# Will this change to a Trainium2 kernel pass its check?

The kernel runs 3 model parts in a row (ditl, santa, persimmon) on the 8 cores of one Trainium2 chip. It is written with Tile and Bass and kept as a source tree under src/, which a build step joins into one file. The check builds it, runs it in the instruction-level simulator with the race detector on, and compares the outputs with a reference. The source before the change passes.

## The change

~~~diff
--- a/src/santa/layer.py
+++ b/src/santa/layer.py
@@ -91,10 +91,8 @@
         ffn.up(env, m, 1, 3, env.b_up)
         env.stream.pause()
         out.add_bias(env, m, 0, 4)
-def down(env, cc, slot, g, nb, i, between=None, then=None):
+def down(env, cc, slot, g, nb, i, between=None):
     part, = ffn.down(env, env.santa, g, nb, i, between)
-    if then:
-        then(env)
     owners(cc, slot, getattr(env.santa, f"z{nb}"), part)
     env.stream.sent(part)
 def owners(cc, slot, z, part):
@@ -125,7 +123,7 @@
     ready = []
     def total(slot, g, nbs, b, stats=None):
         return lambda s: ready.extend(sends(env, slot, g, nbs, ffn.add_up(env, m, s, g, nbs, b, stats)))
-    with tc.collective(replica_groups=ALL, shared_outs=[c.hp[:], c.hs[:], c.xr[:], env.y1[1][:, :, :, :], m.z0[:]], sems=8) as cc:
+    with tc.collective(replica_groups=ALL, shared_outs=[c.hp[:], c.hs[:], c.xr[:], env.y1[1][:, :, :, :]], sems=8) as cc:
         ffn.up(env, m, 0, 1, env.b_up, {1: total((2, 6), 1, (1, 3), 7, c.work)})
         stream.pause()
         ditl.store(env, 5)
@@ -133,8 +131,8 @@
         ffn.up(env, m, 0, 2, env.b_up, {0: persimmon.level(env), 1: persimmon.norm(env)})
         stream.pause()
         persimmon.share(env, cc, 0, 7)
+        persimmon.share_rows(env, cc, 4)
         exchange.to_core_0(env, cc, *env.later, *ready)
-        persimmon.share_rows(env, cc, 4)
         ffn.up(env, m, 0, 3, env.b_up)
         stream.pause()
         stream.behind(c.h, c.hp)
@@ -142,12 +140,15 @@
         persimmon.load_output(env)
         store(env, 1, 0)
         store(env, 1, 2)
-        down(env, cc, 3, 0, 0, 0, persimmon.project(env), persimmon.rotate)
+        part, = ffn.down(env, m, 0, 0, 0, persimmon.project(env))
+        persimmon.rotate(env)
+    landing = [m.z0[:], m.z1[:], m.z2[:], m.z3a[:], m.z3b[:], c.mixes[:], c.ys[:], env.y1[0][:, :, :, :]]
+    with tc.collective(replica_groups=ALL, shared_outs=landing, sems=12) as cc:
+        ready.clear()
+        owners(cc, 3, m.z0, part)
+        stream.sent(part)
         store(env, 1, 1)
         store(env, 1, 3)
-    landing = [m.z1[:], m.z2[:], m.z3a[:], m.z3b[:], c.mixes[:], c.ys[:], env.y1[0][:, :, :, :]]
-    with tc.collective(replica_groups=ALL, shared_outs=landing, sems=11) as cc:
-        ready.clear()
         def steps(*fs):
             def f(s, t):
                 for g in fs:
@@ -158,11 +159,12 @@
             ready.clear()
         down(env, cc, 0, 0, 2, 1, persimmon.score(env))
         persimmon.base(env)
-        down(env, cc, 1, 0, 1, 2, steps({2: total((4, 5), 0, (0, 2), 4)}, persimmon.weigh(env)))
-        send()
+        down(env, cc, 1, 0, 1, 2, persimmon.weigh(env))
+        ffn.down(env, m, 0, 3, 3, steps(persimmon.collect(env), {0: total((4, 5), 0, (0, 2), 4), 2: total((6,), 0, (1,), 5)}), last=True)
+        early, ready[:] = ready[:2], ready[2:]
+        exchange.to_core_0(env, cc, *early)
         for nb in (0, 2):
             store(env, 0, nb)
-        ffn.down(env, m, 0, 3, 3, steps(persimmon.collect(env), {2: total((6,), 0, (1,), 5)}), last=True)
         owners(cc, 2, m.z3a, m.part03a)
         persimmon.mix(env, cc, 3)
         owners(cc, 8, m.z3b, m.part03b)
~~~

## Review

The diff moves z0's owners exchange, store(1,1), store(1,3) and share_rows in src/santa/layer.py. What does the unchanged file look like up to line 80?

~~~text
$ cat -n src/santa/layer.py | sed -n '1,80p'
1	from src.common import exchange, warm
2	from src.common.section import section
3	from src.common.types import ALL
4	from src.ditl import layer as ditl
5	from src.persimmon import layer as persimmon
6	from src.persimmon import weights as persimmon_weights
7	from src.santa import attention, ffn, fold, ln, out, plan, qkv, weights
8	def load(env):
9	    env.santa = env.arena.table("b", plan.TABLE)
10	    env.pack_b = fold.load(env, env.santa)
11	    out.build(env, env.santa)
12	    env.stream.pause()
13	    persimmon_weights.keys(env, (1, 2))
14	def early(env):
15	    nc, m = env.nc, env.santa
16	    env.pack_b.turn(nc, env.arena.bank(3), env.consts.ident)
17	    fold.bias(env, m)
18	def give(cc, slot, m, g, i):
19	    nb = out.ORDER[i]
20	    zs = [getattr(m, f"zo{g}{n}")[:] for n in out.ORDER[i - 1 : i + 1]] if i % 2 else None
21	    exchange.scatter(cc, slot + i // 2, getattr(m, f"zo{g}{nb}")[:], getattr(m, f"po{g}{nb}")[:], "R (S i) t f -> S (R i) t f", i=16, wait=i % 2 == 1, acquire=zs)
22	def attention_half(env):
23	    tc, m, x, c = env.tc, env.santa, env.ditl.y, env.consts
24	    landing = [m.xs0[:], m.xs1[:], m.kvs[:]] + [getattr(m, f"zo1{n}")[:] for n in range(4)]
25	    with tc.collective(replica_groups=ALL, shared_outs=landing, sems=5) as cc:
26	        warm.up(env, 2, 7)
27	        ln.first(env, m, x)
28	        exchange.gather(cc, 0, m.xs1[:], m.xt1[:], "R p k i -> S p R k i")
29	        env.pack_b.out(env.nc, m.cols[:], "b_q", "b_m")
30	        fold.bias_out(env, m)
31	        qkv.keys_values(env, m)
32	        exchange.settle(env, m.xt1)
33	        exchange.gather(cc, 1, m.kvs[:], m.kv[:], "R p k t -> S p R k t")
34	        exchange.settle(env, m.kv)
35	        exchange.gather(cc, 2, m.xs0[:], m.xt0[:], "R p k i -> S p R k i")
36	        out.load(env, m)
37	        persimmon.load(env)
38	        env.stream.behind(m.xt0, m.kv)
39	        weights.out(env)
40	        persimmon_weights.keys(env, (0,))
41	        persimmon.turn_keys(env, range(4, 12), 0)
42	        warm.up(env, 12, 3, 1)
43	        qkv.later(env, m)
44	        attention.run(env, m, out.Products(env, m, 1, (1, 3, 5)))
45	        for i in range(4):
46	            give(cc, 3, m, 1, i)
47	        env.stream.behind(*(getattr(m, f"po1{n}") for n in range(4)))
48	        weights.down(env, (0,))
49	    at = {name: env.pack_b.at[name][0] for name in env.pack_b.at}
50	    env.b_up, gains = at["b_up"], (at["g_m"], at["b_m"])
51	    landing = [getattr(m, f"zo0{n}")[:] for n in range(4)] + [m.h2s1a[:], m.h2s1b[:], m.h2s0[:], env.y0_all[:, :, :]]
52	    with tc.collective(replica_groups=ALL, shared_outs=landing, sems=6) as cc:
53	        rest, one, two = out.Products(env, m, 0, (6, 7)), ln.Second(env, m, 1, c.power3), ln.Second(env, m, 0, c.power4)
54	        out.sums(env, m, 1, 0, x, 1)
55	        with section(env, "b_ln2", 0) as s:
56	            out.add(env, m, s, 1, 1, x)
57	            one.spread(s)
58	            turns = iter((2, 2, 2, 0))
59	            one.level(s, lambda: rest.run(s, next(turns), dve=False))
60	            env.nc.tensor.wait_ge(s.dve.sem, s.dve.n)
61	            one.turn(s, gains)
62	            s.free(s.dve, *env.arena.banks(0))
63	            s.free(s.act, m.cols, *env.arena.banks(2))
64	            rest.free_own(s)
65	        exchange.gather(cc, 2, m.h2s1a[:], m.h21a[:], "R p k i -> S p R k i")
66	        exchange.settle(env, m.h21a)
67	        exchange.gather(cc, 5, m.h2s1b[:], m.h21b[:], "R p k i -> S p R k i")
68	        out.products(env, rest, 6, 1, (4, 5, 6, 7))
69	        persimmon.coefficients(env)
70	        persimmon.turn_keys(env, range(4), 0, (0, 1))
71	        out.add_bias(env, m, 1, 2, hold_pool=True)
72	        for i in range(4):
73	            give(cc, 0, m, 0, i)
74	        env.stream.behind(*(getattr(m, f"po0{n}") for n in range(4)))
75	        weights.down(env, range(1, 4))
76	        warm.up(env, 8, 7, 0)
77	        ffn.up_first(env, m, env.b_up)
78	        env.stream.pause()
79	        out.sums(env, m, 0, 0, x, 0)
80	        ditl.finish(env, cc, 4)
~~~

What do down and up in src/santa/ffn.py call at each step, and which sections, banks and waits do they hold?

~~~text
$ cat -n src/santa/ffn.py | sed -n '1,80p'
1	from src.common.groups import Groups
2	from src.common.section import section
3	from src.common.types import ACT, ADD
4	from src.santa import config as cfg
5	FIRST, SECOND = [*range(0, 5), *range(8, 13)], [*range(5, 8), *range(13, 16)]
6	def moving(m, g, k):
7	    if not g:
8	        return m.h2s0[:, :, k, :]
9	    return m.h2s1a[:, :, FIRST.index(k), :] if k in FIRST else m.h2s1b[:, :, SECOND.index(k), :]
10	def tokens(m, g):
11	    return (m.h2s1a, m.h2s1b) if g else (m.h2s0,)
12	def w_up(env):
13	    return [env.stream.get(f"b_up{j}") for j in range(4)]
14	def weights(env, n, k):
15	    return w_up(env)[k // 4][:, k % 4, n * 128 : (n + 1) * 128]
16	def up_first(env, m, bias):
17	    nc, a = env.nc, env.arena
18	    with section(env, "b_up1", 0) as s:
19	        for ks in (FIRST, SECOND):
20	            for n in range(4):
21	                for k in ks:
22	                    last = nc.tensor.matmul(a.bank(4 + n)[:, 0:384], weights(env, n, k), moving(m, 1, k), start=k == FIRST[0], stop=k == SECOND[-1])
23	                if ks is SECOND:
24	                    nc.scalar.wait_ge(s.pe.sem, s.pe.up(last))
25	                    s.act.up(gelu(env, m, s, 1, n, a.bank(4 + n), bias))
26	                    s.free(s.act, *a.banks(4 + n))
27	                    if n % 2:
28	                        s.free(s.act, getattr(m, f"hid1{n // 2}"))
29	        env.stream.go(nc.tensor)
30	        s.free(s.pe, m.h2s1a, m.h2s1b, *w_up(env))
31	        s.free(s.act, m.cols)
32	def gelu(env, m, s, g, n, bank, bias):
33	    out = getattr(m, f"hid{g}{n // 2}")[:, n % 2, :].rearrange("p (t s i) -> p s t i", t=3, s=8)
34	    return env.nc.scalar.activation(out, bank[:, 0:384].rearrange("p (s t i) -> p s t i", s=8, t=3), ACT.Gelu_apprx_tanh, bias=m.cols[:, bias + n : bias + n + 1])
35	def up(env, m, g, part, bias, steps={}):
36	    nc, a = env.nc, env.arena
37	    with section(env, f"b_up{g}{part}", part % 2) as s:
38	        groups = Groups(env, s, (4, 5))
39	        for n in (2 * part, 2 * part + 1):
40	            if n % 2 in steps:
41	                steps[n % 2](s)
42	            def matmuls(bank):
43	                for k in range(cfg.KT):
44	                    last = nc.tensor.matmul(bank[:, 0:384], weights(env, n, k), moving(m, g, k), start=k == 0, stop=k == cfg.KT - 1)
45	                return last
46	            groups.run(matmuls, (nc.scalar, s.act, lambda bank: [gelu(env, m, s, g, n, bank, bias)]))
47	            s.free(s.act, a.psum[4 + n % 2])
48	        if g == 0 and part == 3:
49	            nc.scalar.preload_act_table(ACT.Exp)
50	        env.stream.go(nc.tensor)
51	        s.free(s.pe, *tokens(m, g), *w_up(env))
52	        s.free(s.act, getattr(m, f"hid{g}{part}"), m.cols)
53	def down(env, m, g, nb, i, between=None, last=False):
54	    nc, a, hids = env.nc, env.arena, [getattr(m, f"hid{g}{i}") for i in range(4)]
55	    parts = [m.part03a, m.part03b] if last else [getattr(m, f"part{g}{nb % (4, 3)[g]}")]
56	    ws = [env.stream.get(f"b_down{j}") for j in range(4)]
57	    with section(env, f"b_down{g}{nb}", i % 2) as s:
58	        groups = Groups(env, s, (6, 7) if i % 2 == 0 else (7, 6))
59	        for t in range(3):
60	            part, at = (m.part03b, 0) if last and t == 2 else (parts[0], t)
61	            def matmuls(bank):
62	                for k in range(cfg.HID):
63	                    last = nc.tensor.matmul(bank, hids[k // 2][:, k % 2, t * 128 : (t + 1) * 128], ws[k // 2][:, k % 2, nb * 512 : (nb + 1) * 512], start=k == 0, stop=k == cfg.HID - 1)
64	                    if between and k == 3:
65	                        between(s, t - 0.5)
66	                return last
67	            groups.run(matmuls, (nc.scalar, s.act, lambda bank: [nc.scalar.copy(part[:, at, :], bank)]))
68	            s.free(s.act, a.psum[groups.banks[t % 2]])
69	            if at == part.shape[1] - 1:
70	                s.free(s.act, part)
71	            if between:
72	                between(s, t)
73	        env.stream.go(nc.tensor)
74	        s.free(s.pe, *hids, *ws)
75	    return parts
76	def add_up(env, m, s, g, nbs, b, stats=None, go=False):
77	    nc, a, pair = env.nc, env.arena, nbs[0] % 2
78	    fold, ps, cols = env.consts.fold[:].rearrange("p t f -> p (t f)"), a.bank(b), slice(512 * pair, 512 * pair + 512)
79	    zs, y, x1 = [getattr(m, f"z{nb}") for nb in nbs], (m.ya, m.yb)[pair] if g else getattr(m, f"yo{nbs[0]}"), (m.x10, m.x11)[g]
80	    rows = slice(0, 128) if len(nbs) == 2 else slice(64 * (nbs[0] // 2), 64 * (nbs[0] // 2) + 64)
~~~

The owners call moves z0 between collectives. What waits and semaphores does the exchange helper file set for scatter and to_core_0?

~~~text
$ cat -n src/common/exchange.py | sed -n '1,80p'
1	from contextlib import contextmanager
2	from concourse import mybir
3	from concourse.replica_groups import get_cc_xor_peer_info
4	from src.common.types import CORES
5	class Due:
6	    total = {}
7	def _land(cc, slot, inc, wait, acquire, sources=()):
8	    key = (id(cc), slot)
9	    Due.total[key] = Due.total.get(key, 0) + inc
10	    if wait:
11	        cc.wait_inc(cc.sems[slot], Due.total.pop(key), acquire=acquire if isinstance(acquire, list) else [acquire], acquire_for_writing=list(sources))
12	def gather(cc, slot, dst, src, pattern, wait=True, acquire=None):
13	    inc = cc.remote_dma_broadcast_einops(dst, src, remote_sem=cc.sems[slot], repeat=pattern)
14	    _land(cc, slot, inc, wait, dst if acquire is None else acquire)
15	def scatter(cc, slot, dst, src, pattern, wait=True, acquire=None, **sizes):
16	    inc = cc.remote_dma_broadcast_einops(dst, src, remote_sem=cc.sems[slot], rearrange=pattern, sizes=sizes or None)
17	    _land(cc, slot, inc, wait, dst if acquire is None else acquire)
18	def settle(env, source):
19	    pool = env.nc.gpsimd
20	    with env.tc.tile_critical(name="settle", done={(env.settled, 1): [source[:]]}):
21	        pool.clobber_nop([pool.lower_ap(source[:])])
22	        pool.nop().then_inc(env.settled, 1)
23	def to_core_0(env, cc, *sends):
24	    for arm in env.tc.SwitchCoreId([mybir.EngineType.Pool], n=128):
25	        rank = arm.logical % CORES
26	        peers = [get_cc_xor_peer_info(arm.logical - rank + r, r, node_id_4=arm.node_id_4) for r in range(CORES)]
27	        to = peers[rank]
28	        for slot, dst, src, whole in sends:
29	            cc.remote_dma(dst[rank], src, remote_sem=cc.sems[slot], pid=to.peer_pid, routing_id=to.peer_routing_id, dma_engine_mask=to.peer_dma_mask)
30	            if rank == 0:
31	                cc.wait_inc(cc.sems[slot], sum(p.peer_dma_mask.bit_count() for p in peers), acquire=[whole])
32	def to_partner(env, cc, slot, dst, src):
33	    for arm in env.tc.SwitchCoreId([mybir.EngineType.Pool], n=128):
34	        to = get_cc_xor_peer_info(arm.logical, 1, node_id_4=arm.node_id_4)
35	        cc.remote_dma(dst, src, remote_sem=cc.sems[slot], pid=to.peer_pid, routing_id=to.peer_routing_id, dma_engine_mask=to.peer_dma_mask)
36	        cc.wait_inc(cc.sems[slot], to.peer_dma_mask.bit_count(), acquire=[dst])
37	def from_core_7(env, cc, slot, dst, src):
38	    for arm in env.tc.SwitchCoreId([mybir.EngineType.Pool], n=128):
39	        rank = arm.logical % CORES
40	        peers = [get_cc_xor_peer_info(arm.logical - rank + 7, 7 ^ r, node_id_4=arm.node_id_4) for r in range(CORES)]
41	        far = peers[0].peer_dma_mask
42	        for r, to in enumerate(peers if rank == 7 else ()):
43	            mask = far if to.peer_dma_mask == far else to.peer_dma_mask ^ far
44	            cc.remote_dma(dst, src(r), remote_sem=cc.sems[slot], pid=to.peer_pid, routing_id=to.peer_routing_id, dma_engine_mask=mask)
45	        cc.wait_inc(cc.sems[slot], far.bit_count(), acquire=[dst])
46	@contextmanager
47	def on_core_0(env):
48	    with env.tc.If(env.pid == 0):
49	        yield
~~~

The Persimmon steps run inside both collectives. What do project, rotate, score, base, weigh, collect and mix call, and at which steps?

~~~text
$ cat -n src/persimmon/layer.py | sed -n '1,80p'
1	from src.common import consts, exchange
2	from src.persimmon import keys, ln, out, plan, prepare, proj, scores, softmax, values, weights
3	from src.persimmon import rotate as turns
4	def load(env):
5	    m = env.persimmon = env.arena.table("c", plan.TABLE)
6	    prepare.load(env, m)
7	def coefficients(env):
8	    for t in (env.santa.ya, env.santa.yb, env.persimmon.work):
9	        env.nc.gpsimd.memset(t[:], 1.0)
10	    prepare.coefficients(env, env.persimmon)
11	    consts.ready_pool(env)
12	def turn_keys(env, ns, which, banks=(6, 7, 4, 5)):
13	    keys.turn(env, env.persimmon, ns, which, banks)
14	def load_projection(env, i):
15	    weights.projection(env, i)
16	def load_values(env, js):
17	    weights.values(env, js)
18	def load_output(env):
19	    weights.out(env)
20	def level(env):
21	    m = env.santa
22	    return lambda s: ln.level(env, env.persimmon, s, (m.ya, m.yb), m.pairs32)
23	def norm(env):
24	    return lambda s: ln.run(env, env.persimmon, s)
25	def share(env, cc, slot, slot2):
26	    m = env.persimmon
27	    exchange.scatter(cc, slot, m.hp[:], m.h[:].rearrange("p k t -> p (k t)"), "R (S i) f -> S (R i) f", i=16)
28	    exchange.gather(cc, slot2, m.hs[:].rearrange("p k t -> p (k t)"), m.hp[112:128, :], "R i f -> S (R i) f")
29	def share_rows(env, cc, slot):
30	    m, ys = env.persimmon, (env.santa.ya, env.santa.yb)
31	    exchange.from_core_7(env, cc, slot, m.xr[:], lambda r: ys[r // 2 % 2][64 * (r // 4) : 64 * (r // 4) + 48, (r % 2) * 256 : (r % 2 + 1) * 256])
32	def base(env):
33	    out.base(env, env.persimmon)
34	def project(env):
35	    return lambda s, t: proj.run(env, env.persimmon, s) if t == 0 else None
36	def rotate(env):
37	    turns.run(env, env.persimmon)
38	def score(env):
39	    m, placed = env.persimmon, []
40	    def step(s, t):
41	        if t == 0.5:
42	            placed.append(turns.place(env, m, s))
43	            s.free(s.act, m.qm)
44	        if t == 1:
45	            placed.pop()()
46	            for j in range(3):
47	                scores.part(env, m, s, j)
48	            scores.free(env, m, s, 0, 2)
49	            env.nc.vector.wait_ge(s.dve.sem, s.dve.n)
50	            softmax.maxima(env, m, s)
51	    return step
52	def weigh(env):
53	    m, spread = env.persimmon, []
54	    def step(s, t):
55	        if t == 0:
56	            softmax.exponents(env, m, s)
57	            spread.append(softmax.spread(env, m, s))
58	        if t == 1.5:
59	            values.sums(env, m, s, spread.pop())
60	    return step
61	def collect(env):
62	    m = env.persimmon
63	    def step(s, t):
64	        if t in (-0.5, 0, 0.5):
65	            values.part(env, m, s, int(2 * t) + 1)
66	        if t == 0.5:
67	            values.weighted(env, m, s)
68	        if t == 1:
69	            values.mixes(env, m, s)
70	    return step
71	def mix(env, cc, slot):
72	    exchange.gather(cc, slot, env.persimmon.mixes[:], env.persimmon.mix[:], "R p k t -> S p R k t")
73	def output(env, slot):
74	    m = env.persimmon
75	    out.run(env, m)
76	    return slot, [m.ys[:, r, :] for r in range(8)], m.y[:], m.ys[:]
77	def finish(env):
78	    with exchange.on_core_0(env):
79	        env.nc.sync.dma_start(out=env.outs[2][:, :], in_=env.persimmon.ys[:].rearrange("p r f -> p (r f)"))
~~~

The helper lines show slots are per collective and that down's step callbacks run at half steps. Hazard: z0 or part00 may share bytes with another landing tile. Where does the Santa plan place z0, part00 and yo0?

~~~text
$ cat -n src/santa/plan.py | sed -n '1,80p'
1	from src.common.types import BF16, F32, KB
2	A = 4 * KB
3	T = A + 196 * KB
4	SLOTS = [A + (100 + 8 * i) * KB for i in range(12)]
5	TABLE = {
6	    "wf": ([128, 8, 512], BF16, A + 44 * KB),
7	    "ga": ([128, 2, 2, 8], BF16, A + 58 * KB + 512),
8	    "ga32": ([128, 2, 2, 8], F32, A + 58 * KB + 576),
9	    "fold": ([128, 2, 256], F32, A + 59 * KB),
10	    "rows": ([44, 128], BF16, A + 43 * KB),
11	    "cols": ([128, 44], F32, T + 6688),
12	    "bias": ([128, 4], F32, T + 6880),
13	    "work": ([128, 64], F32, A + 8 * KB),
14	    "brow": ([128, 1024], BF16, A),
15	    "xn": ([128, 1024], BF16, A + 6 * KB),
16	    **{f"xt{g}": ([128, 8, 48], BF16, A + 40 * KB + 768 * g) for g in range(2)},
17	    "xs0": ([128, 8, 8, 48], BF16, A + 12 * KB),
18	    "xs1": ([128, 8, 8, 48], BF16, A + 18 * KB),
19	    "kv": ([128, 2, 96], BF16, A + 42 * KB),
20	    "kvs": ([128, 8, 2, 96], BF16, A + 64 * KB),
21	    "q": ([128, 2, 768], BF16, A + 28 * KB),
22	    "kt": ([128, 768], BF16, A + 31 * KB),
23	    "vt": ([128, 768], BF16, A + 32 * KB + 512),
24	    "v": ([128, 6, 128], BF16, A + 34 * KB),
25	    "p": ([128, 3, 768], BF16, A + 18 * KB),
26	    "pt": ([128, 2, 768], BF16, A + 24 * KB),
27	    "mixq": ([128, 2, 128], BF16, A + 67 * KB),
28	    "nm": ([128, 12], F32, A + 67 * KB + 512),
29	    "sums": ([128, 12], F32, A + 67 * KB + 576),
30	    "rec": ([128, 12], F32, A + 67 * KB + 640),
31	    "mix0": ([128, 2, 384], BF16, A + 3 * KB + 512),
32	    "mix1": ([128, 2, 384], BF16, A + 2 * KB),
33	    "pairs32": ([128, 128], F32, A + 27 * KB),
34	    "pairs16": ([128, 128], BF16, A + 27 * KB + 512),
35	    "zeros": ([1, 128], BF16, A + 27 * KB + 768),
36	    **{f"po1{i}": ([128, 3, 512], BF16, SLOTS[5 + i // 2] + i % 2 * 3 * KB) for i in range(4)},
37	    **{f"po0{i}": ([128, 3, 512], BF16, A + (18, 21, 28, 31)[i] * KB) for i in range(4)},
38	    **{f"zo{g}{i}": ([128, 3, 512], BF16, SLOTS[8 + 2 * g + i // 2] + i % 2 * 3 * KB) for g in range(2) for i in range(4)},
39	    "x11": ([128, 1024], F32, A + 12 * KB),
40	    "x10": ([128, 1024], F32, A + 16 * KB),
41	    "xn21": ([128, 1024], BF16, A + 36 * KB),
42	    "xn20": ([128, 1024], BF16, A + 2 * KB),
43	    "h21a": ([128, 10, 48], BF16, A + 24 * KB),
44	    "h21b": ([128, 6, 48], BF16, A + 24 * KB + 960),
45	    "h20": ([128, 16, 48], BF16, A + 25 * KB + 512),
46	    "h2s1a": ([128, 8, 10, 48], BF16, A + 40 * KB),
47	    "h2s1b": ([128, 8, 6, 48], BF16, A + 47 * KB + 512),
48	    "h2s0": ([128, 8, 16, 48], BF16, A + 52 * KB),
49	    **{f"hid{g}{i}": ([128, 2, 384], BF16, A + (28 + 6 * g) * KB + 1536 * i) for g in range(2) for i in range(4)},
50	    **{f"part1{i}": ([128, 3, 512], BF16, (A + 20 * KB, SLOTS[11], SLOTS[11] + 3 * KB)[i]) for i in range(3)},
51	    **{f"part0{i}": ([128, 3, 512], BF16, A + (52 + 3 * i) * KB) for i in range(3)},
52	    **{f"z{i}": ([128, 3, 512], BF16, A + (64 + 3 * i) * KB) for i in range(4)},
53	    **{f"{n}{ab}": ([128, 2 - i, 512], BF16, A + (at + 2 * i) * KB) for n, at in (("part03", 61), ("z3", 73)) for i, ab in enumerate("ab")},
54	    "ya": ([128, 512], BF16, A + 5 * KB),
55	    "yb": ([128, 512], BF16, A + 6 * KB),
56	    **{f"yo{i}": ([128, 512], BF16, A + (24 + i) * KB) for i in range(4)},
57	}
~~~

The sections order work by parity and by tile release. What does section in src/common/section.py publish on free?

~~~text
$ cat -n src/common/section.py | sed -n '1,80p'
1	from contextlib import contextmanager
2	ENGINES = ("pe", "act", "dve", "pool", "sp")
3	class Count:
4	    def __init__(self, sem):
5	        self.sem, self.n = sem, 0
6	    def up(self, inst, by=1):
7	        inst.then_inc(self.sem, by)
8	        self.n += by
9	        return self.n
10	class Section:
11	    def __init__(self, sems, done):
12	        self.done = done
13	        for name, sem in zip(ENGINES, sems):
14	            setattr(self, name, Count(sem))
15	    def free(self, count, *tensors, at=None):
16	        self.done.setdefault((count.sem, count.n if at is None else at), []).extend(t[:] for t in tensors)
17	@contextmanager
18	def section(env, name, which=0):
19	    done = {}
20	    s = Section(env.sems[which], done)
21	    with env.tc.tile_critical(name=name, done=done):
22	        yield s
23	        for e in ENGINES:
24	            c = getattr(s, e)
25	            if c.n:
26	                done.setdefault((c.sem, c.n), [])
~~~

The plan puts z0 at A+64 KB and part00 at A+52 KB. New hazard: owners of z0 and persimmon.mix share slot 3 in one collective. Where does lib/ define the increment waits and collective?

~~~text
$ grep -rnE 'def (wait_inc|collective|remote_dma|remote_dma_broadcast_einops|SwitchCoreId|tile_critical)\b|wait_inc' lib/concourse
(library or docs, not printed)
~~~

What does docs/ state on wait_inc, shared_outs and collective?

~~~text
$ grep -rnE 'wait_inc|shared_outs|collective\(' docs
(library or docs, not printed)
~~~

In lib/concourse/tile.py the wait_inc body sits at line 727. How does it treat an earlier total on the same semaphore, and does the marker itself execute anything?

~~~text
$ cat -n lib/concourse/tile.py | sed -n '727,806p'
(library or docs, not printed)
~~~

On a collective's own slot and without block_collective the wait_inc marker itself executes nothing; z0's reader waits for the arrivals, and mixes' increments on slot 3 could meet it. Where does tile.py treat the semaphore ring and a second use of a slot?

~~~text
$ grep -rnE '_announced|_refuse_a_slot|ring of|max_sems|collective_sems|n_collective|num_collective' lib/concourse/tile.py
(library or docs, not printed)
~~~

docs/trainium-docs/programming-models/02-tile.md line 120 says a section's entry may wait for earlier wait_inc marks. When does that hold, and which option changes it?

~~~text
$ cat -n docs/trainium-docs/programming-models/02-tile.md | sed -n '112,136p'
(library or docs, not printed)
~~~

lib/concourse/tile.py line 2337 starts the collective ring text. How many slots does it want for separately awaited sets?

~~~text
$ cat -n lib/concourse/tile.py | sed -n '2335,2400p'
(library or docs, not printed)
~~~

Line 120 has the entry wait only without done=, and src/common/section.py line 21 passes done=. lib/concourse/tile.py lines 2361 to 2363 want one slot per separately awaited set.

## Verdict

1. The z0 scatter moves into the second block_0 collective and keeps slot 3; persimmon.mix(env, cc, 3) gathers mixes on slot 3 there too. Before, two collectives separated these slots.
2. exchange.py lines 7-17 announce each set by wait_inc on the collective's own slots without block_collective, so the marker itself executes nothing (tile.py 737-751); the readers wait. z0's reader is add_up, now inside down 3 at t=0. Counts accumulate.
3. A fast core needs z0 and z2 at itself before its mixes: in the last ffn.down their sum is at t=0 and the mixes are at t=1. That proves every core sent them, not that z0 arrived at a third core or was awaited there. Its mixes increments can reach that core's slot 3 and make up the count for z0. Sections have done= (section.py 21), so the entry of down 2 or 1 need not wait for z0.
4. Placement: z0 is A+64 to 67 KB, part00 A+52 to 55, yo0 A+24; they are disjoint.
5. Banks: down uses 6 and 7, the sums of the second block_0 collective 4 and 5.
6. share_rows before to_core_0 keeps one Pool order on every core. Deadlock is likely absent; ring size and the detector's rule were not read and stay open. The slot 3 race weighs most.

Forecast: semaphore race.

## The check

~~~text
tile_stack_ditl_santa_persimmon.py: 50 modules, 2149 lines
E   concourse.bass_interp.WorkerRaceCondition: Worker process crashed during simulation: 1 (exit code 1), 3 (exit code 1), 4 (exit code 1), 5 (exit code 1), 6 (exit code 1), 7 (exit code 1), 8 (exit code 1)
E   Worker 1 raised bass_rust.SemaphoreRace: core 4 (I-6269) increments semaphore 143:collective_9_88 from 18 to 20 and is ordered neither after PE (I-16276)'s wait for it >= 16 nor after core 5 (I-5532) (incremented it to 2), core 4 (I-5532) (incremented it to 4), core 6 (I-5532) (incremented it to 6), core 2 (I-5532) (incremented it to 8), core 3 (I-5532) (incremented it to 10), core 0 (I-5532) (incremented it to 12), core 7 (I-5532) (incremented it to 14), core 1 (I-5532) (incremented it to 16), which that wait counted: on hardware it may land first and be what that wait saw instead.
E   (The other workers' errors are in this exception's `raised`, and on stderr.)
1 failed
~~~

## Finding the cause

The check did report a semaphore race: 16 counted by PE's wait, then core 4 raising 16 + 2 = 18 to 20 on collective_9_88. Which slot numbers do the changed lines of src/santa/layer.py give, and is 11 free?

~~~text
$ grep -rnE 'cc, |total\(|total_last|output\(env|sems=|owners' src/santa/layer.py
18:def give(cc, slot, m, g, i):
21:    exchange.scatter(cc, slot + i // 2, getattr(m, f"zo{g}{nb}")[:], getattr(m, f"po{g}{nb}")[:], "R (S i) t f -> S (R i) t f", i=16, wait=i % 2 == 1, acquire=zs)
25:    with tc.collective(replica_groups=ALL, shared_outs=landing, sems=5) as cc:
28:        exchange.gather(cc, 0, m.xs1[:], m.xt1[:], "R p k i -> S p R k i")
33:        exchange.gather(cc, 1, m.kvs[:], m.kv[:], "R p k t -> S p R k t")
35:        exchange.gather(cc, 2, m.xs0[:], m.xt0[:], "R p k i -> S p R k i")
46:            give(cc, 3, m, 1, i)
52:    with tc.collective(replica_groups=ALL, shared_outs=landing, sems=6) as cc:
65:        exchange.gather(cc, 2, m.h2s1a[:], m.h21a[:], "R p k i -> S p R k i")
67:        exchange.gather(cc, 5, m.h2s1b[:], m.h21b[:], "R p k i -> S p R k i")
73:            give(cc, 0, m, 0, i)
80:        ditl.finish(env, cc, 4)
90:        exchange.gather(cc, 3, m.h2s0[:], m.h20[:], "R p k i -> S p R k i")
94:def down(env, cc, slot, g, nb, i, between=None):
96:    owners(cc, slot, getattr(env.santa, f"z{nb}"), part)
98:def owners(cc, slot, z, part):
99:    exchange.scatter(cc, slot, z[:], part[:], "R (S i) t f -> S (R i) t f", i=16)
111:    with tc.collective(replica_groups=ALL, shared_outs=[m.z0[:], m.z1[:], m.z2[:], m.z3[:]], sems=4) as cc:
113:            down(env, cc, i, 1, nb, i)
124:    def total(slot, g, nbs, b, stats=None):
126:    with tc.collective(replica_groups=ALL, shared_outs=[c.hp[:], c.hs[:], c.xr[:], env.y1[1][:, :, :, :]], sems=8) as cc:
127:        ffn.up(env, m, 0, 1, env.b_up, {1: total((2, 6), 1, (1, 3), 7, c.work)})
133:        persimmon.share(env, cc, 0, 7)
134:        persimmon.share_rows(env, cc, 4)
135:        exchange.to_core_0(env, cc, *env.later, *ready)
140:        persimmon.load_output(env)
146:    with tc.collective(replica_groups=ALL, shared_outs=landing, sems=12) as cc:
148:        owners(cc, 3, m.z0, part)
158:            exchange.to_core_0(env, cc, *ready)
160:        down(env, cc, 0, 0, 2, 1, persimmon.score(env))
162:        down(env, cc, 1, 0, 1, 2, persimmon.weigh(env))
163:        ffn.down(env, m, 0, 3, 3, steps(persimmon.collect(env), {0: total((4, 5), 0, (0, 2), 4), 2: total((6,), 0, (1,), 5)}), last=True)
165:        exchange.to_core_0(env, cc, *early)
168:        owners(cc, 2, m.z3a, m.part03a)
169:        persimmon.mix(env, cc, 3)
170:        owners(cc, 8, m.z3b, m.part03b)
173:        total_last(env, ready, 9, (0, 1), m.z3a, m.yo3, first, 4)
175:        ready.append(persimmon.output(env, 7))
176:        total_last(env, ready, 10, (2,), m.z3b, m.yo2, second, 5)
183:def total_last(env, ready, slot, ts, z, y, rows, b):
~~~

The message names the instructions only by number. Does check.log tie I-6269, I-5532 or I-16276 to source lines?

~~~text
$ grep -rnE 'I-6269|I-5532|I-16276|layer\.py|exchange\.py|ffn\.py' check.log
31:bass_rust.SemaphoreRace: core 4 (I-6269) increments semaphore 143:collective_9_88 from 18 to 20 and is ordered neither after PE's earlier waits for it nor after every update those waits counted: on hardware it may be what one of them saw instead.
47:bass_rust.SemaphoreRace: core 3 (I-6269) increments semaphore 143:collective_9_88 from 18 to 20 and is ordered neither after PE's earlier waits for it nor after every update those waits counted: on hardware it may be what one of them saw instead.
63:bass_rust.SemaphoreRace: core 3 (I-6269) increments semaphore 143:collective_9_88 from 18 to 20 and is ordered neither after PE's earlier waits for it nor after every update those waits counted: on hardware it may be what one of them saw instead.
79:bass_rust.SemaphoreRace: core 3 (I-6269) increments semaphore 143:collective_9_88 from 18 to 20 and is ordered neither after PE's earlier waits for it nor after every update those waits counted: on hardware it may be what one of them saw instead.
95:bass_rust.SemaphoreRace: core 4 (I-6269) increments semaphore 143:collective_9_88 from 18 to 20 and is ordered neither after PE (I-16276)'s wait for it >= 16 nor after core 5 (I-5532) (incremented it to 2), core 4 (I-5532) (incremented it to 4), core 6 (I-5532) (incremented it to 6), core 2 (I-5532) (incremented it 
111:bass_rust.SemaphoreRace: core 3 (I-6269) increments semaphore 143:collective_9_88 from 18 to 20 and is ordered neither after PE's earlier waits for it nor after every update those waits counted: on hardware it may be what one of them saw instead.
127:bass_rust.SemaphoreRace: core 3 (I-6269) increments semaphore 143:collective_9_88 from 18 to 20 and is ordered neither after PE's earlier waits for it nor after every update those waits counted: on hardware it may be what one of them saw instead.
142:E   Worker 1 raised bass_rust.SemaphoreRace: core 4 (I-6269) increments semaphore 143:collective_9_88 from 18 to 20 and is ordered neither after PE (I-16276)'s wait for it >= 16 nor after core 5 (I-5532) (incremented it to 2), core 4 (I-5532) (incremented it to 4), core 6 (I-5532) (incremented it to 6), core 2 (I-5
~~~

Line 146 takes 12 slots; the printed lines use 0 to 10 and 3 twice (lines 148 and 169), so 11 is free. check.log ties no source line to I-5532 or I-6269. Does the kernel pass with z0 on its own slot?

The message names collective_9_88: eight increments of 2 from I-5532, one per core, make the 16 that PE (I-16276) waits for; I-6269 of core 4 then raises it from 18 to 20 with no order after that wait. In src/santa/layer.py line 148 scatters z0 on slot 3, and line 169 gathers mixes on slot 3 of the same collective, so I-5532 is likely the z0 send and I-6269 the mixes send. PE waits for z0 before the fold matmuls of add_up. As far as these sets go, a core can send mixes once its own z0 and z2 are in, while another core still awaits a slower core's z0; the count of 16 cannot tell the two sets apart. The change set it off by moving the z0 send into this collective with its old slot number.

~~~diff
--- a/src/santa/layer.py
+++ b/src/santa/layer.py
@@ -145,7 +145,7 @@
     landing = [m.z0[:], m.z1[:], m.z2[:], m.z3a[:], m.z3b[:], c.mixes[:], c.ys[:], env.y1[0][:, :, :, :]]
     with tc.collective(replica_groups=ALL, shared_outs=landing, sems=12) as cc:
         ready.clear()
-        owners(cc, 3, m.z0, part)
+        owners(cc, 11, m.z0, part)
         stream.sent(part)
         store(env, 1, 1)
         store(env, 1, 3)
~~~

The check will likely pass: slot 11 is one of the 12 slots taken and no printed line of the collective uses it, so z0 and mixes get separate counts. The moved sends, stores and sums keep their places. The likeliest other outcome is a second race that the first one hid.

~~~text
tile_stack_ditl_santa_persimmon.py: 50 modules, 2149 lines
Relative error of output 0 in the simulator: 2.430e-03
Relative error of output 1 in the simulator: 4.882e-03
Relative error of output 2 in the simulator: 5.131e-03
1 passed
~~~

## Why

In src/santa/layer.py the change moves the scatter of z0 into the second collective of block_0 on its old slot 3, where persimmon.mix gathers mixes. The race detector reported PE's wait for collective_9_88 to reach 16, counted from one increment of 2 by each of the eight cores, and core 4's increment from 18 to 20, ordered neither after that wait nor after those increments. The log gives only instruction numbers, so matching them to the z0 and mixes sends is an inference. Changing only z0's slot from 3 to 11 made the check pass, which bears out the shared slot as the cause. To carry away: z0 and mixes on one slot of one collective failed; z0 in the first collective, as before the change, and z0 on slot 11 of the second both passed.

Read before the verdict: src/santa/layer.py:1-80, src/santa/ffn.py:1-80, src/common/exchange.py:1-80, src/persimmon/layer.py:1-80, src/santa/plan.py:1-80, src/common/section.py:1-80, lib/concourse/tile.py:727-806, docs/trainium-docs/programming-models/02-tile.md:112-136, lib/concourse/tile.py:2335-2400.
